# Will this change to a Trainium2 kernel pass its check?

The kernel runs 3 model parts in a row (internlm, longf, tinymoe) on the 8 cores of one Trainium2 chip. It is written with Tile and Bass and kept as a source tree under src/, which a build step joins into one file. The check builds it, runs it in the instruction-level simulator with the race detector on, and compares the outputs with a reference. The source before the change passes.

## The change

~~~diff
--- a/src/common/memory.py
+++ b/src/common/memory.py
@@ -4,8 +4,8 @@
 X_OWN = WEIGHTS2 + 23_040
 Y_ALL = X_OWN + 2560
 PARTS = Y_ALL + 8192
-FIRST = PARTS + 6144
-BIASES = FIRST + 4096
+OWN_ROWS = PARTS + 6144
+BIASES = OWN_ROWS + 4096
 WORK = BIASES + 1792
 WORK_END = END
 EARLY = C
--- a/src/internlm/attention.py
+++ b/src/internlm/attention.py
@@ -4,7 +4,7 @@
 from src.common.types import BF16, F32, P
 from src.internlm.config import HEAD, QUERIES, SCALE, TILES
 BANK_TILES = 4
-LATER = (0, TILES - 1)
+LATER = (TILES - 1,)
 def score(k, plan, i, g):
     ring = k.pairs if i < BANK_TILES else k.wide
     out = ring.take("score", [P, i + 1, P], F32)
--- a/src/internlm/output.py
+++ b/src/internlm/output.py
@@ -13,7 +13,7 @@
 def own_first(plan):
     return plan.y_far[:, TILES * FAR_COLUMNS :]
 def project_near(k, link, plan, i):
-    out = project_columns(k, k.outputs if i else k.lone, plan, i, plan.w_near, plan.x_near[:, i, :])
+    out = project_columns(k, k.outputs, plan, i, plan.w_near, plan.x_near[:, i, :])
     if i == 0:
         copy(k.nc, "act", own_first(plan), out[:])
         return
@@ -21,7 +21,7 @@
     copy(k.nc, "dve", y[:], out[:])
     link.gather(plan.y_near[i][:], y[:], "R t c -> S t R c")
 def project_far(k, plan, i):
-    out = project_columns(k, k.far if i else k.lone, plan, i, plan.w_far, plan.x_far[:, i, :])
+    out = project_columns(k, k.far, plan, i, plan.w_far, plan.x_far[:, i, :])
     copy(k.nc, "act", own_far(plan, i), out[:])
 def send_far(link, plan):
     plan.landed = link.to_first([plan.far[:, :, :]], [(lambda rank: plan.far[rank, :, :], plan.y_far[:])])
--- a/src/internlm/plan.py
+++ b/src/internlm/plan.py
@@ -1,5 +1,5 @@
 from src.common.arena import A, B, C, D, Ring
-from src.common.memory import FIRST, GATHERED, WORK, WORK_END, X_OWN, Y_ALL
+from src.common.memory import GATHERED, WORK, WORK_END, X_OWN, Y_ALL
 from src.common.types import BF16, CORES, F32, P
 from src.internlm.config import ANGLE_PARTS, CHUNKS, FAR_COLUMNS, HEAD, NEAR_COLUMNS, PACK, QUERIES, STEPS, TILES, TURNED, WEIGHTS, WIDTH
 class Plan:
@@ -11,9 +11,8 @@
         for w in (1, 2, 0):
             for c in range(CHUNKS):
                 name, width = WEIGHTS[w]
-                self.w[c][w] = s.take(name, [P, STEPS // CHUNKS, width], BF16, "load-attn1" if w else "load-attn2")
+                self.w[c][w] = s.take(name, [P, STEPS // CHUNKS, width], BF16, "load-attn1")
         self.xT = Ring(a, "xT", [P, STEPS, P], BF16, D, 2, "attn1")
-        self.first_xT = a.sbuf("first_xT", [P, STEPS, P], BF16, FIRST, "attn1-attn2")
         self.mix_all = [a.sbuf("mix_all", [P, CORES, QUERIES, P], BF16, GATHERED + 4096 * i, "load-proj1") for i in tiles]
         s = k.area(D + 28_672, D + 36_864)
         self.w_near = s.take("w_near", [P, CORES, QUERIES, NEAR_COLUMNS], BF16, "load-proj1")
@@ -37,7 +36,6 @@
         ]
         self.root = s.take("root", [P, TILES], F32, "load-attn1")
         self.mean_square = s.take("mean_square", [P, TILES], F32, "load-attn1")
-        self.squares = s.take("squares", [P, 2], F32, "load-attn1")
         self.raw = s.ring("raw", [P, TURNED, HEAD], BF16, 1, "attn1")
         self.qk = s.ring("qk", [P, TURNED, HEAD], BF16, 1, "attn1")
         self.part = s.ring("part", [P, 2, TURNED, HEAD], BF16, 1, "attn1")
--- a/src/internlm/qkv.py
+++ b/src/internlm/qkv.py
@@ -1,8 +1,7 @@
 from src.common.evac import copy, scaled
 from src.common.pe import flip
 from src.common.types import ALU, BF16, F32, P
-from src.internlm.config import CHUNKS, HEAD, QKV, QUERIES, STEPS, TURNED, WEIGHTS
-QUERY, KEY = range(QUERIES), range(QUERIES, TURNED)
+from src.internlm.config import CHUNKS, HEAD, QKV, STEPS, TURNED, WEIGHTS
 SIZE = STEPS // CHUNKS
 def spot(weight):
     at = sum(width for _, width in WEIGHTS[:weight])
@@ -22,7 +21,7 @@
     raw = plan.raws[i] = plan.raw.take()
     wide = qkv[:, heads[0] * HEAD : (heads[-1] + 1) * HEAD]
     scaled(k.nc, "act", raw[:, some].rearrange("t h e -> t (h e)"), wide, root)
-    if heads[-1] == KEY[0]:
+    if heads[-1] == TURNED - 1:
         scaled(k.nc, "act", plan.v[:, i, :], qkv[:, TURNED * HEAD :], root)
 def turn_heads(k, plan, i, heads=range(TURNED)):
     nc, count, some = k.nc, len(heads), slice(heads[0], heads[-1] + 1)
--- a/src/internlm/tokens.py
+++ b/src/internlm/tokens.py
@@ -18,21 +18,13 @@
 def scale_tokens(k, plan, i):
     plan.scaled[i] = plan.xg.take()
     k.nc.vector.tensor_tensor(plan.scaled[i][:], plan.x[i][:], plan.gain[:], ALU.mult)
-def square_half(k, plan, i, half):
-    columns = slice(half * WIDTH // 2, (half + 1) * WIDTH // 2)
-    mean_square(k.nc, plan.squares[:, half : half + 1], plan.x[i][:, columns], WIDTH, plan.junk.take()[:, columns])
-def add_squares(k, plan, i, core):
-    k.nc.gpsimd.tensor_tensor(plan.mean_square[:, i : i + 1], plan.squares[:, 0:1], plan.squares[:, 1:2], ALU.add)
-    roots(k, plan, i, core)
 def statistics(k, plan, i, core):
     mean_square(k.nc, plan.mean_square[:, i : i + 1], plan.x[i][:], WIDTH, plan.junk.take()[:])
-    roots(k, plan, i, core)
-def roots(k, plan, i, core):
     inverse_root(k.nc, plan.root[:, i : i + 1], plan.mean_square[:, i : i + 1], EPS, k.consts.half[:])
     k.nc.gpsimd.tensor_copy(plan.x_near[:, i, :], plan.x[i][:, near_columns(core)])
     k.nc.gpsimd.tensor_copy(plan.x_far[:, i, :], plan.x[i][:, far_columns(core)])
 def flip_tokens(k, plan, i):
-    xT = plan.flipped[i] = plan.xT.take() if i else plan.first_xT
+    xT = plan.flipped[i] = plan.xT.take()
     blocks = plan.scaled[i][:].rearrange("t (p s) -> t s p", s=STEPS)
     for half, engine in enumerate(("dve", "act")):
         bank = k.flips.take("flip", [P, HALF, P], BF16)
--- a/src/longf/plan.py
+++ b/src/longf/plan.py
@@ -1,5 +1,5 @@
 from src.common.arena import D
-from src.common.memory import BIASES, EARLY, FIRST, GATHERED, LATE, PARTS, WEIGHTS2, WORK, WORK_END, X_OWN
+from src.common.memory import BIASES, EARLY, GATHERED, LATE, OWN_ROWS, PARTS, WEIGHTS2, WORK, WORK_END, X_OWN
 from src.common.types import BF16, CORES, F32, P
 from src.longf.config import HALF, HEADS, HIDDEN_STEPS, NEAR, NEAR_OWN, NEAR_TILES, OWN, QKV, ROWS, STEPS, TILES, TOKENS, WIDTH
 class Plan:
@@ -46,7 +46,7 @@
         s = k.area(WORK_END - 1760, WORK_END - 160)
         self.scratch = s.ring("scratch2", [P, 24], F32, 2, "crit2-ffn2")
     def _own(self, k):
-        s = k.area(FIRST, BIASES)
+        s = k.area(OWN_ROWS, BIASES)
         self.near_rows = s.take("near_rows", [NEAR_OWN, WIDTH], BF16, "crit2-out")
         self.own_out = s.take("own_out", [NEAR_OWN, WIDTH], BF16, "crit2-out")
         self.midT = s.take("mid2T", [P, STEPS, OWN], BF16, "ffn2")
@@ -58,6 +58,6 @@
         s = k.area(GATHERED + 12_288, GATHERED + 20_480)
         self.midT_all = s.take("mid2T_all", [P, CORES, STEPS, OWN], BF16, "attn2-ffn2")
         self.x_own = s.take("x2_own", [P, HALF], BF16, "attn2-ffn2")
-        s = k.area(PARTS, FIRST)
+        s = k.area(PARTS, OWN_ROWS)
         self.parts = [s.take("parts2", [P, TILES // 2, WIDTH], BF16, "ffn2") for _ in range(TILES // 2)]
 
--- a/src/schedule.py
+++ b/src/schedule.py
@@ -24,7 +24,7 @@
 from src.tinymoe import tokens as tokens3
 from src.tinymoe.pipeline import Pipeline
 from src.tinymoe.plan import Plan as Plan3
-LATER_SENDS = 14
+LATER_SENDS = 13
 class Schedule:
     def __init__(self, k):
         self.k = k
@@ -44,43 +44,32 @@
     def begin(self):
         self.load(loads1.first_loads(self.k, self.one))
         self.core, self.pool_core = self.k.nc.sync.partition_id(), self.k.nc.gpsimd.partition_id()
-        self.connect([t[:] for t in self.one.mix_all[1:-1] + [self.one.y_near[i] for i in (1, 2, 3)]], 2 * TILES1 - 4, spare=LATER_SENDS)
+        self.connect([t[:] for t in self.one.mix_all[:-1] + [self.one.y_near[i] for i in (1, 2, 3)]], 2 * TILES1 - 3, spare=LATER_SENDS)
     def internlm(self):
         k, p = self.k, self.one
         def kv(i, c):
             if c == 0:
                 qkv1.open_bank(k, p, i)
-            qkv1.project(k, p, i, c, (1, 2), c == 0, (i, c) == (0, 1))
+            qkv1.project(k, p, i, c, (1, 2), c == 0, False)
         def q(i, c):
-            if (i, c) == (0, 0):
-                qkv1.open_bank(k, p, i)
-            qkv1.project(k, p, i, c, (0,), (i, c) == (0, 0), c == 1)
+            qkv1.project(k, p, i, c, (0,), False, c == 1)
         return {
             "load_w_o": lambda: self.load(loads1.output_loads(k, p, self.pool_core)),
             "stats": lambda i: tokens1.statistics(k, p, i, self.pool_core),
-            "square": lambda i, half: tokens1.square_half(k, p, i, half),
-            "add_squares": lambda i: tokens1.add_squares(k, p, i, self.pool_core),
             "flip": lambda i: tokens1.flip_tokens(k, p, i),
             "spread_gain": lambda: tokens1.spread_gain(k, p),
             "scale": lambda i: tokens1.scale_tokens(k, p, i),
             "kv": kv,
             "q": q,
             "raise_heads": lambda i: qkv1.scale_heads(k, p, i),
-            "raise_key": lambda: qkv1.scale_heads(k, p, 0, qkv1.KEY),
-            "raise_query": lambda: qkv1.scale_heads(k, p, 0, qkv1.QUERY),
             "turn": lambda i: qkv1.turn_heads(k, p, i),
-            "turn_key": lambda: qkv1.turn_heads(k, p, 0, qkv1.KEY),
-            "turn_query": lambda: qkv1.turn_heads(k, p, 0, qkv1.QUERY),
-            "flip_key": lambda: qkv1.flip_heads(k, p, 0, qkv1.KEY),
-            "flip_query": lambda: qkv1.flip_heads(k, p, 0, qkv1.QUERY),
             "flip_heads": lambda i: qkv1.flip_heads(k, p, i),
             "weigh": lambda i: attention1.weigh(k, p, i),
             "begin_weights": lambda i: attention1.begin_weights(k, p, i),
             "end_weights": lambda i: attention1.end_weights(k, p, i),
             "flip_weights": lambda i, *engines: attention1.flip_weights(k, p, i, engines or ("dve", "act")),
             "score": lambda i: attention1.score_heads(k, p, i),
-            "mix": lambda i: (attention1.mix_values(k, p, i), i and attention1.gather_heads(self.link, p, i)),
-            "send_first": lambda: attention1.gather_heads(self.link, p, 0),
+            "mix": lambda i: (attention1.mix_values(k, p, i), attention1.gather_heads(self.link, p, i)),
             "near_out": lambda i: output1.project_near(k, self.link, p, i),
             "far_out": lambda i: output1.project_far(k, p, i),
             "send_far": lambda: output1.send_far(self.link, p),
@@ -93,8 +82,8 @@
             arrivals = (p.near_mix_all, p.near_parts, p.near_out_rows, self.one.mix_all[-1], self.one.y_near[4])
             self.connect([t[:] for t in arrivals], 5, "near")
         def last_links():
-            arrivals = (p.mix_all, p.midT_all, *p.parts, self.three.parts, self.three.y_all, self.one.mix_all[0])
-            self.connect([*(t[:] for t in arrivals), self.one.far[:, :, :]], 9, "last")
+            arrivals = (p.mix_all, p.midT_all, *p.parts, self.three.parts, self.three.y_all)
+            self.connect([*(t[:] for t in arrivals), self.one.far[:, :, :]], 8, "last")
         group = attention2.near_group()
         tile = attention2.tile_group
         near_steps = (
--- a/src/score.py
+++ b/src/score.py
@@ -13,21 +13,12 @@
 kv = step("kv")
 q = step("q")
 raise_heads = step("raise_heads")
-raise_key = step("raise_key")
-raise_query = step("raise_query")
 turn = step("turn")
-turn_key = step("turn_key")
-turn_query = step("turn_query")
-flip_key = step("flip_key")
-flip_query = step("flip_query")
 score = step("score")
-square = step("square")
-add_squares = step("add_squares")
 flip_heads = step("flip_heads")
 weigh = step("weigh")
 flip_weights = step("flip_weights")
 mix = step("mix")
-send_first = step("send_first")
 begin_weights = step("begin_weights")
 end_weights = step("end_weights")
 near_out = step("near_out")
@@ -75,13 +66,13 @@
 load_lower = step("load_lower")
 INTERNLM = (
     spread_gain(), wake(20), scale(0), flip(0), stats(0), load_biases(), load_rows(),
-    kv(0, 0), scale(1), flip(1), stats(1), kv(0, 1), raise_key(), turn_key(), scale(2), load_w_o(), load_heads(),
-    kv(1, 0), kv(1, 1), flip_key(), flip(2), stats(2), q(1, 0), q(1, 1), scale(3), raise_heads(1), turn(1), kv(2, 0),
-    flip(3), stats(3), kv(2, 1), flip_heads(1), q(2, 0), score(1), begin_weights(1), q(2, 1), raise_heads(2), end_weights(1), turn(2),
-    kv(3, 0), late_consts(), kv(3, 1), flip_weights(1), scale(4), q(3, 0), flip_heads(2), mix(1), q(3, 1), raise_heads(3),
-    score(2), begin_weights(2), turn(3), square(4, 0), flip(4), flip_heads(3), end_weights(2), score(3), flip_weights(2, "act", "act"),
-    begin_weights(3), kv(4, 0), mix(2), kv(4, 1), end_weights(3), flip_weights(3), square(4, 1), add_squares(4), q(4, 0), mix(3), q(4, 1),
-    raise_heads(4), turn(4), near_out(1), flip_heads(4), score(4), begin_weights(4), near_out(2), end_weights(4), near_out(3),
+    kv(0, 0), scale(1), flip(1), stats(1), kv(0, 1), scale(2), kv(1, 0), kv(1, 1), flip(2), q(0, 0), q(0, 1), raise_heads(0), turn(0),
+    load_w_o(), stats(2), load_heads(), q(1, 0), scale(3), flip_heads(0), weigh(0), q(1, 1), raise_heads(1), turn(1), stats(3),
+    kv(2, 0), kv(2, 1), flip_heads(1), flip_weights(0), flip(3), weigh(1), mix(0), q(2, 0), scale(4), q(2, 1), raise_heads(2), turn(2),
+    stats(4), late_consts(),
+    kv(3, 0), flip_heads(2), flip_weights(1), kv(3, 1), mix(1), weigh(2), flip(4), q(3, 0), q(3, 1), raise_heads(3), turn(3),
+    flip_weights(2), kv(4, 0), flip_heads(3), mix(2), weigh(3), kv(4, 1), q(4, 0), q(4, 1), flip_weights(3), raise_heads(4), turn(4), mix(3),
+    near_out(1), flip_heads(4), score(4), begin_weights(4), near_out(2), end_weights(4), near_out(3),
 )
 CROSSING = (
     links(0), near_consts(), flip2(0), project2(0), flip2(1), flip_heads2(0), project2(1), flip2(2), mark(1),
@@ -89,20 +80,19 @@
 )
 LONGF = (
     near_attend(0), mix(4), near_attend(1), near(0), warm(2), near_attend(2), near_attend(3),
-    flip_rows(), weigh2(0), mark(2), load_small(), load_lift(0, 1, after=2), load_lift(1, after=2), q(0, 0), q(0, 1), raise_query(), near_out(4),
+    flip_rows(), weigh2(0), mark(2), load_small(), load_lift(0, 1, after=2), load_lift(1, after=2), near_out(4),
     near(1), far_out(3), near(2), far_out(2), near(3), near(4), near(5), near(6),
-    turn_query(), merge_gains(), far_out(4), weigh2(1), wake(4),
-    near(7), far_out(1), near(8), mark_sent(3), flip2(3), project2(3), load_lower(0, after=3), load_lift(2), flip_heads2(3),
-    flip_query(), load_own(), score(0),
+    weigh2(1), merge_gains(), flip2(3), project2(3),
+    near(7), near(8), mark_sent(3), load_lower(0, after=3), load_lift(2), flip_heads2(3), far_out(4), far_out(0), near_out(0), load_own(),
 )
 TINYMOE = (
-    flip3(), keep3(), begin_weights(0), links(1), lift(0, 0), lift(0, 1), flip_weights2(0), end_weights(0), mix2(0), weigh2(2), lift(0, 2),
-    flip_weights2(1), mix2(1), lift(0, 3), flip_weights(0), flip_weights2(2), weigh2(3), lift(1, 0), mix2(2), mix(0), scales(), lift(1, 1),
-    flip_weights2(3), lift(1, 2), mix2(3), own(0),
-    load_lower(1), load_lift(3), load_lower(2), load_lift(4), factors(), gate(0), lift(1, 3), near(9), gate(1), spread_norm(0), spread_norm(1), lower(0),
-    lift(2, 0), lift(2, 1), own(1), lift(2, 2), lift(2, 3),
-    own(2), mark_sent(6), load_lower(3, after=6), load_lower(4), send_first(), gate(2), lower(1), expert(3), own_lift(0), own_lift(1), own_lift(2),
-    own_lower(0), own_lower(1), own(3), own_lower(2), own_lower(3), own(4), far_out(0), near_out(0), send_far(),
-    store_near(1, 2, 3, 4), store_far(), expert(4), own(5), lower(4), finish(0), own(6), finish(1), finish(2),
+    flip3(), keep3(), far_out(1), links(1), flip_weights2(0), mix2(0), weigh2(2), flip_weights2(1), lift(0, 0), mix2(1), lift(0, 1),
+    flip_weights2(2),
+    weigh2(3), mix2(2), lift(0, 2), lift(0, 3), flip_weights2(3), mix2(3), own(0), load_lower(1), load_lift(3),
+    load_lower(2), lift(1, 0), scales(), send_far(), lift(1, 1), lift(1, 2), factors(), gate(0), lift(1, 3), gate(1), near(9),
+    spread_norm(0), spread_norm(1), lower(0), lift(2, 0), lift(2, 1), own(1), lift(2, 2), lift(2, 3), own(2), mark_sent(6),
+    load_lift(4, after=6), load_lower(3), load_lower(4), gate(2), lower(1), expert(3), own_lift(0), own_lift(1), own_lift(2),
+    own_lower(0), own_lower(1), own(3), own_lower(2), own_lower(3), own(4),
+    store_near(1, 2, 3, 4), store_far(), expert(4), lower(4), finish(0), own(5), own(6), finish(1), finish(2),
 )
 
~~~

## Review

The diff moves tile 0 of internlm to the front, drops first_xT and ends the lifetime of weight 0 (placed third) at attn1 instead of attn2. This look at src/internlm/plan.py asks where the weights, xT, mix_all and the output tiles lie and which phases they carry.

~~~text
$ cat -n src/internlm/plan.py | sed -n '1,75p'
1	from src.common.arena import A, B, C, D, Ring
2	from src.common.memory import FIRST, GATHERED, WORK, WORK_END, X_OWN, Y_ALL
3	from src.common.types import BF16, CORES, F32, P
4	from src.internlm.config import ANGLE_PARTS, CHUNKS, FAR_COLUMNS, HEAD, NEAR_COLUMNS, PACK, QUERIES, STEPS, TILES, TURNED, WEIGHTS, WIDTH
5	class Plan:
6	    def __init__(self, k):
7	        a = k.arena
8	        tiles = range(TILES)
9	        self.x = [a.sbuf("x", [P, WIDTH], BF16, C + 4096 * i, "load-attn1") for i in tiles]
10	        s, self.w = k.area(C + 20_480, C + 36_864), [[None] * len(WEIGHTS) for _ in range(CHUNKS)]
11	        for w in (1, 2, 0):
12	            for c in range(CHUNKS):
13	                name, width = WEIGHTS[w]
14	                self.w[c][w] = s.take(name, [P, STEPS // CHUNKS, width], BF16, "load-attn1" if w else "load-attn2")
15	        self.xT = Ring(a, "xT", [P, STEPS, P], BF16, D, 2, "attn1")
16	        self.first_xT = a.sbuf("first_xT", [P, STEPS, P], BF16, FIRST, "attn1-attn2")
17	        self.mix_all = [a.sbuf("mix_all", [P, CORES, QUERIES, P], BF16, GATHERED + 4096 * i, "load-proj1") for i in tiles]
18	        s = k.area(D + 28_672, D + 36_864)
19	        self.w_near = s.take("w_near", [P, CORES, QUERIES, NEAR_COLUMNS], BF16, "load-proj1")
20	        self.w_far = s.take("w_far", [P, CORES, QUERIES, FAR_COLUMNS], BF16, "load-proj1")
21	        self.y = Ring(a, "y", [P, NEAR_COLUMNS], BF16, B + 24_576, 3, "proj1-attn2")
22	        s = k.area(X_OWN, Y_ALL)
23	        self.x_near = s.take("x_near", [P, TILES, NEAR_COLUMNS], BF16, "load-proj1")
24	        self.x_far = s.take("x_far", [P, TILES, FAR_COLUMNS], BF16, "load-proj1")
25	        self.y_near = {
26	            i: a.sbuf("y_near", [P, CORES, NEAR_COLUMNS], BF16, Y_ALL + 1536 * (i - 1), "load-attn2") for i in tiles if i
27	        }
28	        self.y_far = a.sbuf("y_far", [P, PACK], BF16, Y_ALL + 6144, "load-attn2")
29	        self.far = k.nc.dram_tensor("far", [CORES, P, PACK], BF16)
30	        self.junk = Ring(a, "junk", [P, WIDTH], BF16, A + 24_576, 1, "load-attn1")
31	        self.xg = Ring(a, "xg", [P, WIDTH], BF16, A + 28_672, 2, "load-attn1")
32	        self.gain = a.sbuf("gain", [P, WIDTH], BF16, B + 25_600, "load-attn1")
33	        self.gain_row = a.sbuf("gain_row", [1, WIDTH], BF16, B + 29_696, "load")
34	        s = k.area(WORK, WORK_END)
35	        self.angles = [
36	            [s.take(name, [P, len(part), HEAD // 2], BF16, "load-attn1") for name in ("cos", "sin")] for part in ANGLE_PARTS
37	        ]
38	        self.root = s.take("root", [P, TILES], F32, "load-attn1")
39	        self.mean_square = s.take("mean_square", [P, TILES], F32, "load-attn1")
40	        self.squares = s.take("squares", [P, 2], F32, "load-attn1")
41	        self.raw = s.ring("raw", [P, TURNED, HEAD], BF16, 1, "attn1")
42	        self.qk = s.ring("qk", [P, TURNED, HEAD], BF16, 1, "attn1")
43	        self.part = s.ring("part", [P, 2, TURNED, HEAD], BF16, 1, "attn1")
44	        self.qkT = s.take("qkT", [P, TILES, TURNED, P], BF16, "attn1")
45	        self.v = s.take("v", [P, TILES, HEAD], BF16, "attn1")
46	        self.weights = s.ring("weights", [P, TILES, P], BF16, 2, "attn1")
47	        self.weightsT = s.ring("weightsT", [P, TILES, QUERIES, P], BF16, 1, "attn1")
48	        self.small = s.ring("small", [P, 4, QUERIES], F32, 4, "attn1")
49	        self.mix = s.ring("mix", [P, QUERIES, P], BF16, 3, "attn1")
50	        self.scaled, self.flipped, self.projected, self.raws, self.heads = {}, {}, {}, {}, {}
51	        self.scores, self.scored, self.weighted, self.mixed = {}, {}, {}, {}
52	    def angles_of(self, i):
53	        part = next(n for n, tiles in enumerate(ANGLE_PARTS) if i in tiles)
54	        return [t[:, i - ANGLE_PARTS[part][0], :] for t in self.angles[part]]
~~~

The lines show xT at D with two slots in attn1, first_xT at FIRST, mix_all from GATHERED in 4096-byte steps through load-proj1, and weights at C+20_480. Next, src/schedule.py, changed by the hunks on connect and LATER_SENDS: which tensors, counts and spare does each connect receive?

~~~text
$ cat -n src/schedule.py | sed -n '24,102p'
24	from src.tinymoe import tokens as tokens3
25	from src.tinymoe.pipeline import Pipeline
26	from src.tinymoe.plan import Plan as Plan3
27	LATER_SENDS = 14
28	class Schedule:
29	    def __init__(self, k):
30	        self.k = k
31	        self.one, self.two, self.three = Plan1(k), Plan2(k), Plan3(k)
32	        self.links = ExitStack()
33	        self.link = self.mark = None
34	        self.steps = self.internlm() | self.longf() | self.tinymoe()
35	    def connect(self, outs, sends, stream=None, spare=0):
36	        self.links.close()
37	        self.link = self.links.enter_context(exchange(self.k.tc, outs, sends, stream, spare))
38	    def play(self, steps):
39	        for step in steps:
40	            self.mark = step.after
41	            self.steps[step.name](*step.numbers)
42	    def load(self, loads):
43	        self.k.stream.load(loads, self.mark)
44	    def begin(self):
45	        self.load(loads1.first_loads(self.k, self.one))
46	        self.core, self.pool_core = self.k.nc.sync.partition_id(), self.k.nc.gpsimd.partition_id()
47	        self.connect([t[:] for t in self.one.mix_all[1:-1] + [self.one.y_near[i] for i in (1, 2, 3)]], 2 * TILES1 - 4, spare=LATER_SENDS)
48	    def internlm(self):
49	        k, p = self.k, self.one
50	        def kv(i, c):
51	            if c == 0:
52	                qkv1.open_bank(k, p, i)
53	            qkv1.project(k, p, i, c, (1, 2), c == 0, (i, c) == (0, 1))
54	        def q(i, c):
55	            if (i, c) == (0, 0):
56	                qkv1.open_bank(k, p, i)
57	            qkv1.project(k, p, i, c, (0,), (i, c) == (0, 0), c == 1)
58	        return {
59	            "load_w_o": lambda: self.load(loads1.output_loads(k, p, self.pool_core)),
60	            "stats": lambda i: tokens1.statistics(k, p, i, self.pool_core),
61	            "square": lambda i, half: tokens1.square_half(k, p, i, half),
62	            "add_squares": lambda i: tokens1.add_squares(k, p, i, self.pool_core),
63	            "flip": lambda i: tokens1.flip_tokens(k, p, i),
64	            "spread_gain": lambda: tokens1.spread_gain(k, p),
65	            "scale": lambda i: tokens1.scale_tokens(k, p, i),
66	            "kv": kv,
67	            "q": q,
68	            "raise_heads": lambda i: qkv1.scale_heads(k, p, i),
69	            "raise_key": lambda: qkv1.scale_heads(k, p, 0, qkv1.KEY),
70	            "raise_query": lambda: qkv1.scale_heads(k, p, 0, qkv1.QUERY),
71	            "turn": lambda i: qkv1.turn_heads(k, p, i),
72	            "turn_key": lambda: qkv1.turn_heads(k, p, 0, qkv1.KEY),
73	            "turn_query": lambda: qkv1.turn_heads(k, p, 0, qkv1.QUERY),
74	            "flip_key": lambda: qkv1.flip_heads(k, p, 0, qkv1.KEY),
75	            "flip_query": lambda: qkv1.flip_heads(k, p, 0, qkv1.QUERY),
76	            "flip_heads": lambda i: qkv1.flip_heads(k, p, i),
77	            "weigh": lambda i: attention1.weigh(k, p, i),
78	            "begin_weights": lambda i: attention1.begin_weights(k, p, i),
79	            "end_weights": lambda i: attention1.end_weights(k, p, i),
80	            "flip_weights": lambda i, *engines: attention1.flip_weights(k, p, i, engines or ("dve", "act")),
81	            "score": lambda i: attention1.score_heads(k, p, i),
82	            "mix": lambda i: (attention1.mix_values(k, p, i), i and attention1.gather_heads(self.link, p, i)),
83	            "send_first": lambda: attention1.gather_heads(self.link, p, 0),
84	            "near_out": lambda i: output1.project_near(k, self.link, p, i),
85	            "far_out": lambda i: output1.project_far(k, p, i),
86	            "send_far": lambda: output1.send_far(self.link, p),
87	            "store_near": lambda *tiles: output1.store_near(k, p, tiles),
88	            "store_far": lambda: output1.store_far(k, self.link, p),
89	        }
90	    def longf(self):
91	        k, p = self.k, self.two
92	        def near_links():
93	            arrivals = (p.near_mix_all, p.near_parts, p.near_out_rows, self.one.mix_all[-1], self.one.y_near[4])
94	            self.connect([t[:] for t in arrivals], 5, "near")
95	        def last_links():
96	            arrivals = (p.mix_all, p.midT_all, *p.parts, self.three.parts, self.three.y_all, self.one.mix_all[0])
97	            self.connect([*(t[:] for t in arrivals), self.one.far[:, :, :]], 9, "last")
98	        group = attention2.near_group()
99	        tile = attention2.tile_group
100	        near_steps = (
101	            lambda: near.begin_projection(k, p, self.one),
102	            lambda: near.end_projection(k, p),
~~~

The lines, from the source before the change, show sends of 2 * TILES1 - 4, 5 and 9, with 14 spare, and 5 + 9 = 14; the diff makes them 2 * TILES1 - 3, 5 and 8, with 13 spare: as 5 + 8 = 13, the totals agree. How does exchange (imported here; connect passes it outs, sends, stream and spare) identify arrivals, and does it tie a send to its order? The name exchange in schedule.py leads to src/common.

~~~text
$ cat -n src/common/exchange.py | sed -n '1,80p'
1	from contextlib import contextmanager
2	from src.common import first
3	from src.common.types import CHIP
4	class Exchange:
5	    def __init__(self, tc, handle, spare):
6	        self.tc, self.handle, self.used = tc, handle, spare
7	    def _send(self, out, src, **pattern):
8	        sem = self.handle.sems[self.used]
9	        self.used += 1
10	        got = self.handle.remote_dma_broadcast_einops(out, src, remote_sem=sem, **pattern)
11	        self.handle.wait_inc(sem, got, acquire=[out])
12	    def to_first(self, wholes, pairs):
13	        sem = self.handle.sems[self.used]
14	        self.used += 1
15	        return sem, first.send(self.tc, self.handle, sem, pairs), wholes
16	    def collect(self, received, store, *queues):
17	        first.collect(self.tc, self.handle, received, store, *queues)
18	    def gather(self, out, src, pattern, **sizes):
19	        self._send(out, src, repeat=pattern, sizes=sizes)
20	    def scatter(self, out, src, pattern, **sizes):
21	        self._send(out, src, rearrange=pattern, sizes=sizes)
22	@contextmanager
23	def exchange(tc, outs, sends, stream=None, spare=0):
24	    with tc.collective(replica_groups=CHIP, shared_outs=outs, sems=sends + spare, stream=stream) as handle:
25	        yield Exchange(tc, handle, spare)
~~~

Exchange gives each send its own semaphore, counted upward from spare. The new score lists flip(2) before q(0, 0) and q(0, 1), while xT has two slots and tile 0 now uses one. Hazard one: flip(2) takes tile 0's slot before its last reads. How does Ring.take in src/common/arena.py handle that, and are lifetimes checked?

~~~text
$ cat -n src/common/arena.py | sed -n '1,80p'
1	from math import prod
2	from src.common.types import BYTES
3	SLOT = 36_864
4	A, B, C, D = (n * SLOT for n in range(4))
5	SMALL = 4 * SLOT
6	END = 212_800
7	BANK = 2048
8	PHASES = ("load", "attn1", "proj1", "attn2", "crit2", "ffn2", "moe", "moe2", "out")
9	def size_of(shape, dtype):
10	    return -(-prod(shape[1:]) * BYTES[dtype] // 32) * 32
11	class Arena:
12	    def __init__(self, tc, stack):
13	        self.pool = stack.enter_context(tc.sbuf_pool(name="arena", bufs=1))
14	        self.banks = stack.enter_context(tc.psum_pool(name="banks", bufs=1))
15	        self.spots = []
16	        self.count = 0
17	    def fresh(self, name):
18	        self.count += 1
19	        return f"{name}_{self.count}"
20	    def claim(self, name, at, size, life):
21	        first, last = (PHASES.index(x) for x in (life.split("-") * 2)[:2])
22	        assert at % 32 == 0 and at + size <= END, (name, at, size)
23	        for other, lo, hi, since, until in self.spots:
24	            clash = at < hi and lo < at + size and first <= until and since <= last
25	            assert not clash, f"{name} and {other} share bytes"
26	        self.spots.append((name, at, at + size, first, last))
27	    def put(self, name, shape, dtype, at):
28	        label = self.fresh(name)
29	        return self.pool.tile(list(shape), dtype, name=label, tag=label, offset=at)
30	    def sbuf(self, name, shape, dtype, at, life):
31	        self.claim(name, at, size_of(shape, dtype), life)
32	        return self.put(name, shape, dtype, at)
33	    def psum(self, name, shape, dtype, bank):
34	        assert bank + -(-prod(shape[1:]) * BYTES[dtype] // BANK) <= 8, name
35	        label = self.fresh(name)
36	        return self.banks.tile(list(shape), dtype, name=label, tag=label, offset=bank * BANK)
37	class Area:
38	    def __init__(self, arena, start, end):
39	        self.arena, self.at, self.end = arena, start, end
40	    def _room(self, name, shape, dtype, count=1):
41	        at = self.at
42	        self.at += size_of(shape, dtype) * count
43	        assert self.at <= self.end, f"{name} ends at {self.at}, past {self.end}"
44	        return at
45	    def take(self, name, shape, dtype, life):
46	        return self.arena.sbuf(name, shape, dtype, self._room(name, shape, dtype), life)
47	    def ring(self, name, shape, dtype, count, life):
48	        return Ring(self.arena, name, shape, dtype, self._room(name, shape, dtype, count), count, life)
49	class Banks:
50	    def __init__(self, arena, banks, width=1):
51	        self.arena, self.places, self.turn = arena, banks[::width], 0
52	    def take(self, name, shape, dtype):
53	        bank = self.places[self.turn % len(self.places)]
54	        self.turn += 1
55	        return self.arena.psum(name, shape, dtype, bank)
56	class Ring:
57	    def __init__(self, arena, name, shape, dtype, at, count, life):
58	        self.arena, self.name, self.shape, self.dtype, self.at, self.count, self.turn = arena, name, list(shape), dtype, at, count, 0
59	        self.size = size_of(shape, dtype)
60	        arena.claim(name, at, self.size * count, life)
61	    def take(self):
62	        at = self.at + self.size * (self.turn % self.count)
63	        self.turn += 1
64	        return self.arena.put(self.name, self.shape, self.dtype, at)
~~~

Ring.take puts a new tile at the slot's offset without looking at pending reads; claim compares lifetimes only at planning. So hazard one rests on what Tile does with two tiles at one offset when the earlier is read after the later is written. Where do docs treat overlapping tiles, releases, stale reads and waits?

~~~text
$ grep -rnE 'overlap|stale|still (in use|live)|overwrit|released|deadlock|cycle' docs
(library or docs, not printed)
~~~

Among the hits, docs/SKILL.md line 167 names pool.tile with an explicit offset and the tiles of a released pool. Hazard one needs that rule. Which lines of lib/concourse, by a narrower pattern on the offset argument, say what happens when a second tile covers a first which is read again later?

~~~text
$ grep -rnE 'offset=[N0-9]|explicit offset|at an offset|offset: int \| None|same bytes|share bytes|release_tile|tile_release|deadlock' lib/concourse
(library or docs, not printed)
~~~

The hits point to lib/concourse/tile_rust.pyi line 128, the offset parameter with which Arena.put places xT, and line 119 of tile_scheduler.py for deadlocks of slot waits. This look reads on from that parameter of tile(): does a later tile at the same offset wait for readers of the earlier one, even those issued after it?

~~~text
$ cat -n lib/concourse/tile_rust.pyi | sed -n '118,190p'
(library or docs, not printed)
~~~

Those lines hold signatures and do not say what happens. docs/SKILL.md line 167 named the placement by offset; this look asks for its rule in docs: when a tile placed at an offset overlaps another, are a read after the overwrite and the slot wait ordered, refused or undefined?

~~~text
$ grep -rnE '(offset=.*(tile|pool|overlap|byte))|((tile|pool).*offset=)|slot.*(wait|release)|release.*(last|slot|reader)' docs/SKILL.md
(library or docs, not printed)
~~~

Line 167 as printed holds no such rule, so the question is still open. These terms over the whole of docs should point to the page which line 167 stands for: which page and lines describe pool.tile with offset, and what do they say of reading a tile after its bytes have gone to another?

~~~text
$ grep -rnE 'pool\.tile\([^)]*offset|`offset=|with `?offset|placed tile|share(s|d)? (its |their )?bytes' docs
(library or docs, not printed)
~~~

The grep pointed to docs/trainium-docs/programming-models/02-tile.md, lines 48 to 64: overlapping offsets are allowed, and a tile's first write gets waits on the tiles written earlier. Which result do these lines give when flip(2) writes the slot of tile 0 and q(0, 0) then reads the older tile?

~~~text
$ cat -n docs/trainium-docs/programming-models/02-tile.md | sed -n '46,66p'
(library or docs, not printed)
~~~

Line 48: the later tile's first write waits until the earlier's last use, so hazard one is a wait by flip(2)'s copies on q(0, 1). Hazard two: kv(1, 0) opens a bank before q(0, 1) ends tile 0's. Either blocks the engine if banks are too few. Which bank rings exist, how wide, and where do they serve internlm?

~~~text
$ grep -rnE 'Banks\(|LATER\b|k\.(lone|pairs|wide|flips|outputs|far|projections?|qkv|banks?)\b|manual_schedule|def open_bank|projected\[' src
src/tinymoe/tokens.py:19:        bank = k.flips.take("flip", [P, SOURCE_STEPS // 2, TOKENS], BF16)
src/schedule.py:132:            "wake": lambda n: keep_warm(k.nc, k.flips.take("warm", [P, P], F32)[:], k.consts.ident[:], n),
src/schedule.py:195:    with tc.manual_schedule():
src/internlm/tokens.py:38:        bank = k.flips.take("flip", [P, HALF, P], BF16)
src/internlm/output.py:16:    out = project_columns(k, k.outputs if i else k.lone, plan, i, plan.w_near, plan.x_near[:, i, :])
src/internlm/output.py:24:    out = project_columns(k, k.far if i else k.lone, plan, i, plan.w_far, plan.x_far[:, i, :])
src/internlm/attention.py:7:LATER = (0, TILES - 1)
src/internlm/attention.py:9:    ring = k.pairs if i < BANK_TILES else k.wide
src/internlm/attention.py:34:        bank = (k.flips if i in LATER else k.turns).take("turn", [P, count, P], BF16)
src/internlm/attention.py:39:    out = (k.sums if i in LATER else k.mixes).take("mix", [HEAD, QUERIES, P], F32)
src/internlm/qkv.py:10:def open_bank(k, plan, i):
src/internlm/qkv.py:11:    plan.projected[i] = k.heads.take("qkv", [P, QKV], F32)
src/internlm/qkv.py:13:    out, xT = plan.projected[i], plan.flipped[i]
src/internlm/qkv.py:21:    some, root, qkv = slice(heads[0], heads[-1] + 1), plan.root[:, i : i + 1], plan.projected[i]
src/internlm/qkv.py:42:    bank = k.flips.take("flip", [P, len(heads), P], BF16)
src/common/program.py:13:        self.flips = Banks(self.arena, [0, 1])
src/common/program.py:14:        self.spread = Banks(self.arena, [2, 3, 4, 5])
src/common/program.py:15:        self.pairs = Banks(self.arena, [2, 3])
src/common/program.py:16:        self.wide = Banks(self.arena, [2, 3, 4, 5], width=2)
src/common/program.py:17:        self.turns = Banks(self.arena, [5, 4])
src/common/program.py:18:        self.mixes = Banks(self.arena, [5])
src/common/program.py:19:        self.heads = Banks(self.arena, [6, 7])
src/common/program.py:20:        self.outputs = Banks(self.arena, [7])
src/common/program.py:21:        self.far = Banks(self.arena, [6, 7])
src/common/program.py:22:        self.near = Banks(self.arena, [2, 3])
src/common/program.py:23:        self.scores = Banks(self.arena, [4, 5, 0, 1, 4, 5, 4, 5, 4, 5])
src/common/program.py:24:        self.sums = Banks(self.arena, [6, 7])
src/common/program.py:25:        self.lifts = Banks(self.arena, [2, 3, 4, 5])
src/common/program.py:26:        self.lone = Banks(self.arena, [0])
src/common/program.py:27:        self.own = Banks(self.arena, [0, 4, 5])
src/longf/params.py:8:    bank = k.flips.take("flip", [P, BLOCKS, 8], BF16)
src/longf/tokens.py:9:    bank = k.flips.take("flip", [P, STEPS, P], BF16)
src/longf/near.py:41:        bank = k.flips.take("flip", [P, STEPS // 2, NEAR], BF16)
src/longf/own.py:25:    out = k.lone.take("out2", [P, HALF], F32)
src/longf/own.py:34:    bank = k.lone.take("flip", [P, BLOCKS, P], BF16)
src/longf/own.py:64:    bank = k.lone.take("rows", [P, HALF], F32)
src/longf/attention.py:44:        bank = k.flips.take("flip", [P, len(group.keys), group.count], BF16)
src/longf/qkv.py:12:    bank = k.flips.take("flip", [P, 2, P], BF16)
~~~

program.py lines 13 and 19 give flips banks 0, 1 and heads banks 6, 7: the first has room for flip(2)'s two halves, the second for both open tiles, so the PE likely reaches q(0, 1). Hazard three: mix_all[0], now gathered early, stays live until near_out(0). Who else lies from GATHERED on, and with which start flags does project accumulate q?

~~~text
$ grep -rnE 'GATHERED|mix_all"|near_parts"|near_out_rows"|k\.area\(|start=(opens|begin|first|start|fresh)|def project\(' src
src/tinymoe/experts.py:30:            end = k.nc.tensor.matmul(bank[:], lhsT=hidden[:, f, :], rhs=columns, start=first, stop=last, skip_group_check=True)
src/tinymoe/plan.py:2:from src.common.memory import GATHERED, WORK, WORK_END
src/tinymoe/plan.py:21:        s = k.area(WORK + 2048, WORK_END - 1760)
src/tinymoe/plan.py:28:        d = k.area(D + 3520, GATHERED)
src/tinymoe/plan.py:35:        self.hidden = k.area(D, D + 1536).ring("hidden3", [P, HIDDEN_STEPS, TOKENS], BF16, 2, "moe-moe2")
src/tinymoe/plan.py:36:        s = k.area(WORK_END - 160, WORK_END)
src/tinymoe/plan.py:40:        s = k.area(GATHERED + 4096, GATHERED + 12_288)
src/internlm/plan.py:2:from src.common.memory import FIRST, GATHERED, WORK, WORK_END, X_OWN, Y_ALL
src/internlm/plan.py:10:        s, self.w = k.area(C + 20_480, C + 36_864), [[None] * len(WEIGHTS) for _ in range(CHUNKS)]
src/internlm/plan.py:17:        self.mix_all = [a.sbuf("mix_all", [P, CORES, QUERIES, P], BF16, GATHERED + 4096 * i, "load-proj1") for i in tiles]
src/internlm/plan.py:18:        s = k.area(D + 28_672, D + 36_864)
src/internlm/plan.py:22:        s = k.area(X_OWN, Y_ALL)
src/internlm/plan.py:34:        s = k.area(WORK, WORK_END)
src/internlm/qkv.py:12:def project(k, plan, i, chunk, weights, start, stop):
src/internlm/qkv.py:19:            k.nc.tensor.matmul(out[:, spot(w)], lhsT=lhsT, rhs=rhs, start=start and first, stop=stop and last, skip_group_check=True)
src/common/memory.py:13:GATHERED = D + 8192
src/common/pe.py:6:        last = nc.tensor.matmul(out, lhsT=lhsT, rhs=rhs, start=start and n == 0, stop=stop and n == len(pairs) - 1)
src/longf/near.py:24:        chain(k.nc, out[h][:], [(lhsT, rhs[:, HALVES[h]]) for lhsT, rhs in pairs], start=start, stop=stop)
src/longf/plan.py:2:from src.common.memory import BIASES, EARLY, FIRST, GATHERED, LATE, PARTS, WEIGHTS2, WORK, WORK_END, X_OWN
src/longf/plan.py:8:        s = k.area(WEIGHTS2, X_OWN)
src/longf/plan.py:13:        s = k.area(BIASES, WORK)
src/longf/plan.py:20:        s = k.area(EARLY, LATE)
src/longf/plan.py:26:        s = k.area(WORK, WORK_END - 1760)
src/longf/plan.py:31:        s = k.area(LATE, LATE + 24_576)
src/longf/plan.py:35:        self.near_mix_all = s.take("near_mix_all", [P, CORES, NEAR], BF16, "attn2-crit2")
src/longf/plan.py:40:        self.near_parts = s.take("near_parts", [NEAR, WIDTH], BF16, "attn2-crit2")
src/longf/plan.py:41:        self.near_out_rows = s.take("near_out_rows", [NEAR, WIDTH], BF16, "attn2-crit2")
src/longf/plan.py:42:        s = k.area(D + 1536, D + 3520)
src/longf/plan.py:46:        s = k.area(WORK_END - 1760, WORK_END - 160)
src/longf/plan.py:49:        s = k.area(FIRST, BIASES)
src/longf/plan.py:53:        s = k.area(WEIGHTS2, WEIGHTS2 + 4608)
src/longf/plan.py:56:        s = k.area(WEIGHTS2 + 4608, WEIGHTS2 + 13_824)
src/longf/plan.py:58:        s = k.area(GATHERED + 12_288, GATHERED + 20_480)
src/longf/plan.py:61:        s = k.area(PARTS, FIRST)
src/longf/own.py:24:def project(k, plan):
src/longf/qkv.py:6:def project(k, plan, j):
~~~

memory.py line 13 and the plan lines show no other area on GATHERED to GATHERED + 4096, so mix_all[0] meets no printed neighbour; qkv.py line 19 gates start by the step's flag, set at kv chunk 0. Still open: what tinymoe/plan.py line 40 places over mix_all[1] and mix_all[2], as those lines do not show it. Does the changed kernel pass?

## Verdict

1. Tile 0 now runs first; first_xT goes, and its gather moves to the first exchange.
2. xT has two slots (plan.py 15), and flip(2) precedes q(0, 0) and q(0, 1). By 02-tile.md line 48, flip(2)'s write waits for tile 0's last use. program.py 13 gives flips two banks, one per half, so the PE can likely issue both transposes and reach q(0, 1): no cycle.
3. kv(1, 0) opens before tile 0 closes; heads has banks 6 and 7 (line 19). kv(2, 0) follows raise_heads(0).
4. q uses start False, but kv chunk 0 starts the same bank as for the other tiles (qkv.py 19).
5. Weight slots, one weightsT slot and three mix slots: the score lists each flip_weights after the preceding mix, so reuse looks likely free of a cycle.
6. Exchange: first 7, then 5 and 8; 5 + 8 = 13 = LATER_SENDS. Each send takes its own semaphore (exchange.py 8-9); how collective allocates them was not read, so reuse stays open.
7. mix_all[0] lives until near_out(0); the printed areas leave GATHERED to GATHERED + 4096 to it.
8. Heaviest and open: tinymoe/plan.py 40 covers mix_all[1] and mix_all[2], and far_out(1) now follows flip3 and keep3. If those write there, they wait on far_out(1); the tiles are likely exchange outputs, which links(1) connects after far_out(1). Likely no cycle.

Forecast: passes.

## The check

~~~text
tile_stack_internlm_longf_tinymoe.py: 40 modules, 1546 lines
Relative error of output 0 in the simulator: 3.708e-03
Relative error of output 1 in the simulator: 6.815e-03
Relative error of output 2 in the simulator: 7.846e-03
1 passed
~~~

## What the pass rests on

The check passed, so the place of far_out(1) after flip3 and keep3 did not block; why is not shown. The open point is what src/tinymoe/plan.py line 40 places over mix_all[1] and mix_all[2]. Which tiles are these, in which phases, and are they the parts and y_all that links(1) connects?

~~~text
$ cat -n src/tinymoe/plan.py | sed -n '18,50p'
18	            self.gate.append(a.sbuf("gate", [P, STEPS, HIDDEN], BF16, lift, lift_life))
19	            self.up.append(a.sbuf("up", [P, STEPS, HIDDEN], BF16, lift + MATRIX, lift_life))
20	            self.down.append(a.sbuf("down", [P, HIDDEN_STEPS, WIDTH], BF16, lower, lower_life))
21	        s = k.area(WORK + 2048, WORK_END - 1760)
22	        self.hT = s.take("hT", [P, STEPS, TOKENS], BF16, "moe-moe2")
23	        self.gated = s.ring("gated", [P, HIDDEN_STEPS, TOKENS], F32, 2, "moe-moe2")
24	        self.lifted = s.ring("lifted", [P, HIDDEN_STEPS, TOKENS], F32, 2, "moe-moe2")
25	        self.root = s.take("root3", [P, TOKENS], F32, "moe-moe2")
26	        self.factor = s.take("factor", [P, EXPERTS, TOKENS], F32, "moe-moe2")
27	        source = SOURCE_WIDTH // P
28	        d = k.area(D + 3520, GATHERED)
29	        self.scale = d.take("scale3", [TOKENS, 1], F32, "moe")
30	        self.high = d.take("high", [TOKENS, 1], BF16, "moe")
31	        self.low = d.take("low", [TOKENS, 1], F32, "moe")
32	        self.scales = d.take("scales", [TOKENS, 2, TOKENS], BF16, "moe")
33	        self.yT = d.take("yT", [P, source, TOKENS], BF16, "moe-moe2")
34	        self.squares = d.take("squares", [P, source, TOKENS], BF16, "moe")
35	        self.hidden = k.area(D, D + 1536).ring("hidden3", [P, HIDDEN_STEPS, TOKENS], BF16, 2, "moe-moe2")
36	        s = k.area(WORK_END - 160, WORK_END)
37	        self.gain_raw = s.take("gain3", [P, STEPS // 2, 2], BF16, "attn2-moe2")
38	        self.merged = s.take("merged", [P, 2, STEPS], F32, "attn2-moe2")
39	        self.gates = s.take("gates", [TOKENS, EXPERTS], BF16, "attn2-moe2")
40	        s = k.area(GATHERED + 4096, GATHERED + 12_288)
41	        self.parts = s.take("parts3", [TOKENS, WIDTH], BF16, "ffn2-out")
42	        self.y_all = s.take("y3_all", [TOKENS, WIDTH], BF16, "ffn2-out")
43	        self.part = a.sbuf("part3", [TOKENS, WIDTH], BF16, C, "moe2-out")
~~~

Those lines show parts3 and y3_all in ffn2-out over mix_all[1] and mix_all[2], both named in last_links, so far_out(1) stands ahead of their first use. A new demand of the change is two open qkv banks: kv(1, 0) opens before q(0, 1) closes tile 0. Who else takes from the heads ring, and where does internlm?

~~~text
$ grep -rnE 'k\.heads\b|\bheads\.take|raise_heads\(|kv\([01], [01]\)' src
src/score.py:69:    kv(0, 0), scale(1), flip(1), stats(1), kv(0, 1), scale(2), kv(1, 0), kv(1, 1), flip(2), q(0, 0), q(0, 1), raise_heads(0), turn(0),
src/score.py:70:    load_w_o(), stats(2), load_heads(), q(1, 0), scale(3), flip_heads(0), weigh(0), q(1, 1), raise_heads(1), turn(1), stats(3),
src/score.py:71:    kv(2, 0), kv(2, 1), flip_heads(1), flip_weights(0), flip(3), weigh(1), mix(0), q(2, 0), scale(4), q(2, 1), raise_heads(2), turn(2),
src/score.py:73:    kv(3, 0), flip_heads(2), flip_weights(1), kv(3, 1), mix(1), weigh(2), flip(4), q(3, 0), q(3, 1), raise_heads(3), turn(3),
src/score.py:74:    flip_weights(2), kv(4, 0), flip_heads(3), mix(2), weigh(3), kv(4, 1), q(4, 0), q(4, 1), flip_weights(3), raise_heads(4), turn(4), mix(3),
src/internlm/qkv.py:10:    plan.projected[i] = k.heads.take("qkv", [P, QKV], F32)
~~~

The same demand is decided where project writes the bank and scale_heads reads it. This look at the start of src/internlm/qkv.py asks whether PE writes of q(0, 1) and the ACT read in scale_heads use one projected tile, which kv(1, 0) would have to wait for if both tiles shared a bank.

~~~text
$ cat -n src/internlm/qkv.py | sed -n '1,30p'
1	from src.common.evac import copy, scaled
2	from src.common.pe import flip
3	from src.common.types import ALU, BF16, F32, P
4	from src.internlm.config import CHUNKS, HEAD, QKV, STEPS, TURNED, WEIGHTS
5	SIZE = STEPS // CHUNKS
6	def spot(weight):
7	    at = sum(width for _, width in WEIGHTS[:weight])
8	    return slice(at, at + WEIGHTS[weight][1])
9	def open_bank(k, plan, i):
10	    plan.projected[i] = k.heads.take("qkv", [P, QKV], F32)
11	def project(k, plan, i, chunk, weights, start, stop):
12	    out, xT = plan.projected[i], plan.flipped[i]
13	    for n in range(SIZE):
14	        for w in weights:
15	            first, last = (n, w) == (0, weights[0]), (n, w) == (SIZE - 1, weights[-1])
16	            rhs = plan.w[chunk][w][:, n, :]
17	            lhsT = xT[:, chunk * SIZE + n, :]
18	            k.nc.tensor.matmul(out[:, spot(w)], lhsT=lhsT, rhs=rhs, start=start and first, stop=stop and last, skip_group_check=True)
19	def scale_heads(k, plan, i, heads=range(TURNED)):
20	    some, root, qkv = slice(heads[0], heads[-1] + 1), plan.root[:, i : i + 1], plan.projected[i]
21	    raw = plan.raws[i] = plan.raw.take()
22	    wide = qkv[:, heads[0] * HEAD : (heads[-1] + 1) * HEAD]
23	    scaled(k.nc, "act", raw[:, some].rearrange("t h e -> t (h e)"), wide, root)
24	    if heads[-1] == TURNED - 1:
25	        scaled(k.nc, "act", plan.v[:, i, :], qkv[:, TURNED * HEAD :], root)
26	def turn_heads(k, plan, i, heads=range(TURNED)):
27	    nc, count, some = k.nc, len(heads), slice(heads[0], heads[-1] + 1)
28	    raw, part, qk = plan.raws[i], plan.part.take(), plan.qk.take()
29	    views = (raw[:, some], part[:, 0, some], part[:, 1, some], qk[:, some])
30	    pairs, straight, crossed, out = (t.rearrange("t h (two e) -> t h two e", two=2) for t in views)
~~~

The grep shows open_bank, qkv.py line 10, as the one taker from k.heads in src, and score.py line 69 opens tile 1 by kv(1, 0) before q(0, 0), q(0, 1) and raise_heads(0). Lines 18 and 23 of qkv.py write and read that one tile. Does the kernel still build when the ring has one bank?

The two banks of k.heads guard the new order, where tile 0's qkv bank stays open from kv(0, 0) until raise_heads(0) while kv(1, 0) writes tile 1's. With one bank, kv(1, 0)'s first matmul must wait for tile 0's last use, the ACT reads in scale_heads, which need q(0, 1). That matmul stands ahead of q(0, 0) and q(0, 1) on the PE in the manual schedule, so the wait should close a cycle and the build should stop on a tile slot.

~~~diff
--- a/src/common/program.py
+++ b/src/common/program.py
@@ -16,7 +16,7 @@
         self.wide = Banks(self.arena, [2, 3, 4, 5], width=2)
         self.turns = Banks(self.arena, [5, 4])
         self.mixes = Banks(self.arena, [5])
-        self.heads = Banks(self.arena, [6, 7])
+        self.heads = Banks(self.arena, [6])
         self.outputs = Banks(self.arena, [7])
         self.far = Banks(self.arena, [6, 7])
         self.near = Banks(self.arena, [2, 3])
~~~

Likely a deadlock at the build: Tile's scheduler should report a qkv tile of the second token tile waiting for the slot of the first, with the PE stuck at the matmul of kv(1, 0). The simulator should never run.

~~~text
tile_stack_internlm_longf_tinymoe.py: 40 modules, 1546 lines
E   concourse.bass_interp.DeadlockException: Deadlock detected!
E   Tile qkv_122_451 (needed by I-452, InstMatmult from src/internlm/qkv.py:18) is waiting for a slot of tag 'qkv_122' (without tag= or offset=, a tile's tag is its name) of pool 'banks' (bufs=1); live tiles on the bytes of that tag's free slots: qkv_115_387.
E   If tiles on the same bytes must be live at the same time, give one of them other bytes, for example with offset= or a larger ring window.
Core 0 deadlocked waiting for tile slot qkv_122_451 (space=PSUM, bytes=262144, tag=Some("qkv_122_banks_100")) in I-452
(cores stuck: [0]; every core's waits and its program are in check.log)
1 failed
~~~

## Why

In src/score.py, line 69, kv(1, 0) precedes q(0, 0), q(0, 1) and raise_heads(0), so two qkv tiles are open at once; k.heads (src/common/program.py, line 19) gives them banks 6 and 7, and the kernel passed. With bank 6 alone the build deadlocked: the matmul at src/internlm/qkv.py, line 18, waited for the slot of qkv_122 while qkv_115 was live there, and the steps that finish and scale tile 0 stand behind kv(1, 0) in the score. The runs do not isolate flip(2)'s reuse of the xT slot, far_out(1) before links(1), or the semaphore counts. In both passing versions, each qkv bank's next qkv tile is opened after the step that scales its earlier one; in the failing build, kv(1, 0) reused bank 6 ahead of raise_heads(0).

Read before the verdict: src/internlm/plan.py:1-75, src/schedule.py:24-102, src/common/exchange.py:1-80, src/common/arena.py:1-80, lib/concourse/tile_rust.pyi:118-190, docs/trainium-docs/programming-models/02-tile.md:46-66.
